# Will this change to a Trainium2 kernel pass its check?

The kernel runs 3 model parts in a row (lintf, moonenc, read2) on the 8 cores of one Trainium2 chip. It is written with Tile and Bass and kept as a source tree under src/, which a build step joins into one file. The check builds it, runs it in the instruction-level simulator with the race detector on, and compares the outputs with a reference. The source before the change passes.

## The change

~~~diff
--- a/src/lintf/front.py
+++ b/src/lintf/front.py
@@ -75,5 +75,9 @@
     with exchange.meet(e, [e.sb("mix_r")]) as cc:
         n = section(e, loads, n)
         exchange.scatter(cc, e.sb("mix_r")[:], e.sb("mixT")[:], "R p (S t) -> S p R t")
+        with e.tc.tile_critical(name="probe", done={(e.sem("probe"), 1): []}):
+            for k in range(1, 9):
+                e.pool.wait_ge(cc.sems[0].sem, 2 * k)
+            e.pool.nop().then_inc(e.sem("probe"), 1)
     return n
 
~~~

## Review

The diff adds a critical section named probe after exchange.scatter in src/lintf/front.py, with waits on cc.sems[0].sem from the pool engine. What do the surrounding lines of front.py say about the exchange, its order and the tiles mix_r and mixT?

~~~text
$ cat -n src/lintf/front.py | sed -n '1,80p'
1	from concourse import mybir
2	from src.common import evac, exchange, stream, warm
3	from src.lintf import attend, norm_in, project, qkv
4	def section(e, loads, n):
5	    s, sb = e.sem, e.sb
6	    done = {
7	        (s("in_vec"), 2): [sb(k)[:] for k in ("ga", "ba", "bq", "bk")],
8	        (s("in_ln"), 12): [sb("in_st")[:]],
9	        (s("in_rstd"), 12): [sb("power")[:]],
10	        (s("in_hn"), 6): [sb("in_mv")[:], *(sb(f"x{g}")[:] for g in range(3))],
11	        (s("in_tp"), 3): [sb(f"hn{i}")[:] for i in range(6)],
12	        (s("in_hT_v"), 2): [e.pairs[0][:], sb("vec")[:]], (s("in_hT_a"), 3): [e.pairs[0][:], sb("vec")[:]],
13	        (s("in_qk_ps"), 3): [sb("wq")[:], sb("wk")[:]],
14	        (s("in_v_ps"), 3): [sb("hT")[:], sb("wv")[:]],
15	        (s("in_xb"), 1): [sb("x_own")[:], sb("row")[:], sb("xb")[:]],
16	        (s("in_elu"), 6): [sb("vec")[:]],
17	        (s("in_qk"), 3): [sb("elu0")[:], sb("elu1")[:], sb("vec")[:], e.pairs[0][:], e.pairs[3][:]],
18	        (s("in_v"), 3): [sb("bv")[:], e.pairs[0][:], e.pairs[3][:]],
19	        (s("in_s_ps"), 12): [sb("qz")[:], sb("kT")[:]],
20	        (s("in_s0"), 6): [e.pairs[2][:], sb("mask3")[:]], (s("in_s1"), 6): [e.pairs[2][:], sb("mask3")[:]],
21	        (s("in_mix"), 3): [*(sb(f"sT{g}{h}")[:] for g in (0, 1) for h in (0, 1)), sb("vaug")[:]],
22	        (s("in_mixn"), 9): [sb("den")[:]],
23	        (s("in_mix_tp"), 3): [sb("mixn")[:]],
24	        (s("in_mixT"), 3): [sb("mixT")[:], e.pairs[1][:]],
25	        (s("in_spare"), 1): [sb("spare")[:]],
26	    }
27	    with e.tc.tile_critical(name="lintf_front", done=done):
28	        e.pool.memset(sb("vaug")[:, :, :, 64:65], 1.0).then_inc(s("in_one"), 1)
29	        e.pool.memset(sb("qz")[:], 0.0).then_inc(s("in_one"), 1)
30	        for eng in (e.pe, e.dve):
31	            eng.wait_ge(s("in_one"), 2)
32	        e.sp.wait_ge(s("in_qk_ps"), 1)
33	        n = stream.feed(e, done, loads, n)
34	        warm.claim(e, done, 7)
35	        warm.fill(e, 7, 20)
36	        evac.table(e, mybir.ActivationFunctionType.Exp).then_inc(s("in_spare"), 1)
37	        norm_in.stats(e, 0)
38	        norm_in.stats(e, 1)
39	        norm_in.vectors(e, 0)
40	        for i in range(2, 6):
41	            norm_in.normalize(e, i - 2)
42	            norm_in.stats(e, i)
43	        norm_in.normalize(e, 4)
44	        norm_in.normalize(e, 5)
45	        norm_in.vectors(e, 1)
46	        project.prepare(e)
47	        norm_in.flip(e, 0)
48	        norm_in.evacuate(e, 0)
49	        norm_in.flip(e, 1)
50	        norm_in.evacuate(e, 1)
51	        warm.fill(e, 7, 5)
52	        qkv.project(e, 0)
53	        qkv.soften(e, 0)
54	        qkv.activate(e, 0)
55	        norm_in.flip(e, 2)
56	        norm_in.evacuate(e, 2)
57	        qkv.project(e, 1)
58	        qkv.soften(e, 1)
59	        qkv.activate(e, 1)
60	        qkv.project(e, 2)
61	        qkv.soften(e, 2)
62	        attend.scores(e, 0)
63	        qkv.activate(e, 2)
64	        attend.scores(e, 1)
65	        attend.mix(e, 0)
66	        attend.scores(e, 2)
67	        attend.turn(e, 0)
68	        attend.mix(e, 1)
69	        attend.turn(e, 1)
70	        attend.mix(e, 2)
71	        attend.turn(e, 2)
72	        warm.fill(e, 7, 10, last=True)
73	    return n
74	def run(e, loads, n):
75	    with exchange.meet(e, [e.sb("mix_r")]) as cc:
76	        n = section(e, loads, n)
77	        exchange.scatter(cc, e.sb("mix_r")[:], e.sb("mixT")[:], "R p (S t) -> S p R t")
78	    return n
~~~

Lines 74 to 78 show the scatter of mixT into mix_r inside exchange.meet, and section() before it; they do not show what cc.sems is. Where do exchange, cc.sems and probe occur in src/?

~~~text
$ grep -rnE 'exchange|\bsems\b|probe|scatter|\.meet\(' src
src/common/env.py:1:from src.common import arena, sems
src/common/env.py:7:        self.base, self.placed, self.sems = nc.sbuf_base + 31 & ~31, {}, {}
src/common/env.py:15:        name = sems.OF.get(name, name)
src/common/env.py:16:        if name not in self.sems:
src/common/env.py:17:            self.sems[name] = self.tc.alloc_semaphore(name)
src/common/env.py:18:        return self.sems[name]
src/common/exchange.py:2:def meet(e, outs, sems=1, stream=None):
src/common/exchange.py:3:    return e.tc.collective(replica_groups=ALL, shared_outs=[o[:] for o in outs], sems=sems, stream=stream)
src/common/exchange.py:5:    n = cc.remote_dma_broadcast_einops(out, src, remote_sem=cc.sems[slot], repeat=pattern)
src/common/exchange.py:6:    cc.wait_inc(cc.sems[slot], n, acquire=[out])
src/common/exchange.py:7:def scatter(cc, out, src, pattern, slot=0, block=False):
src/common/exchange.py:8:    n = cc.remote_dma_broadcast_einops(out, src, remote_sem=cc.sems[slot], rearrange=pattern)
src/common/exchange.py:9:    cc.wait_inc(cc.sems[slot], n, acquire=[out], block_collective=block)
src/moonenc/handover.py:2:from src.common import evac, exchange, warm
src/moonenc/handover.py:14:    with exchange.meet(e, [sb("m_hT_all")], stream="features") as cc:
src/moonenc/layer.py:2:from src.common import evac, exchange, stream, warm
src/moonenc/layer.py:23:    with exchange.meet(e, [sb("m_mix_r")]) as cc:
src/moonenc/layer.py:52:        exchange.scatter(cc, sb("m_mix_r")[:], sb("m_mixT")[:], "R p (S t) -> S p R t", block=True)
src/moonenc/layer.py:71:    with exchange.meet(e, [got]) as cc:
src/moonenc/layer.py:94:            exchange.gather(cc, got[:], out[:], "R p f -> S p R f")
src/moonenc/layer.py:99:    exchange.gather(cc, e.sb("m_hT_all")[:].rearrange("p c (r t) -> p c r t", r=8), e.sb("m_hT")[:], "R p c t -> S p c R t")
src/read2/run.py:1:from src.common import exchange
src/read2/run.py:5:    with exchange.meet(e, [sb("r_hidT_all")]) as cc:
src/read2/run.py:7:        exchange.gather(cc, sb("r_hidT_all")[:], sb("r_hidT")[:], "R p m t -> S p R m t")
src/read2/run.py:11:    with exchange.meet(e, [sb("r_o"), sb("r_mls"), y0_all], sems=3) as cc:
src/read2/run.py:12:        exchange.gather(cc, y0_all[:, :], sb("y0")[:], "R p c -> S (R p) c", slot=2)
src/read2/run.py:16:        exchange.gather(cc, sb("r_mls")[:], sb("r_ml")[:], "R p k -> S p R k", slot=1)
src/read2/run.py:17:        exchange.gather(cc, sb("r_o")[:], sb("r_send")[:], "R p f -> S p R f")
src/lintf/mlp.py:2:from src.common import exchange, pipe, stream
src/lintf/mlp.py:40:    with exchange.meet(e, [sb("yr0"), sb("yr1")], sems=2) as cc:
src/lintf/mlp.py:47:            exchange.scatter(cc, sb(f"yr{k}")[:], sb(f"yT{k}")[:], "R p S c t -> S p R c t", slot=k)
src/lintf/project.py:2:from src.common import evac, exchange, norms, pipe, stream, warm
src/lintf/project.py:61:    with exchange.meet(e, [sb("h2T_a0"), sb("h2T_a1")], sems=2) as cc:
src/lintf/project.py:76:            exchange.gather(cc, sb(f"h2T_a{k}")[:], sb("h2T")[:, k], "R p c t -> S p R c t", slot=k)
src/lintf/front.py:2:from src.common import evac, exchange, stream, warm
src/lintf/front.py:75:    with exchange.meet(e, [e.sb("mix_r")]) as cc:
src/lintf/front.py:77:        exchange.scatter(cc, e.sb("mix_r")[:], e.sb("mixT")[:], "R p (S t) -> S p R t")
~~~

exchange.py lines 5 to 9 pass cc.sems[slot] as remote_sem and then call cc.wait_inc with acquire. Where does the library define collective, wait_inc, remote_dma_broadcast_einops and tile_critical?

~~~text
$ grep -rnE 'def (collective|wait_inc|remote_dma_broadcast_einops|tile_critical|remote_dma_broadcast|alloc_semaphore|wait_ge|nop)\b|class .*(Collective|Critical)' lib/concourse
(library or docs, not printed)
~~~

The grep pointed to lib/concourse/tile.py lines 603, 727, 952 and 2266, and to tile_rust.pyi line 849. What does TileCollectiveContext do with its semaphores and with wait_inc, and which objects does sems hold?

~~~text
$ cat -n lib/concourse/tile.py | sed -n '603,682p'
(library or docs, not printed)
~~~

Lines 603 to 682 say that a collective takes its sems from a ring of semaphores that the TileContext holds, and that the ready signal waits by value; they do not show the slot's attributes. What do the lines after them say of wait_inc's value and of the type behind cc.sems?

~~~text
$ cat -n lib/concourse/tile.py | sed -n '683,760p'
(library or docs, not printed)
~~~

Lines 683 to 760 say that for a slot of sems the marker of wait_inc itself executes nothing by default and becomes a Pool wait with block_collective=True, and that cs will gain inc; the handle type is bass.CollectiveSemaphoreHandle. What do the library sources say of how the race detector treats a wait that more than one increment can meet?

~~~text
$ grep -rnE '[Ss]emaphore race|[Ss]em(aphore)?_?[Rr]ace|SemaphoreRace|ambiguous|can meet|different increments|SemRace' lib/concourse
(library or docs, not printed)
~~~

race_detector.pyi line 42 was pointed to, and an ambiguous count appears in cube_alltoall.py line 342. Which pages in docs speak of critical sections, done maps, semaphore races and broadcast increments?

~~~text
$ grep -rnE 'tile_critical|done=|[Ss]emaphore race|race detector|SemaphoreRace|remote_sem|wait_inc' docs
(library or docs, not printed)
~~~

docs/trainium-docs/programming-models/02-tile.md lines 118 to 160 and 328 to 330 were pointed to. The probe lists its own semaphore and touches no tensor. What do lines 166 to 190 require of a kernel that waits inside a section?

~~~text
$ cat -n docs/trainium-docs/programming-models/02-tile.md | sed -n '166,206p'
(library or docs, not printed)
~~~

Item 10 on line 177 is about a section whose body waits for earlier ordinary code: it names a NoSync dependency, or in some cases a barrier, against the section being issued too early and hanging. Does src/schedule.py fix the Pool order around run of front.py, the scatter and the probe section?

~~~text
$ cat -n src/schedule.py | sed -n '1,30p'
1	from concourse import bass, mybir
2	from src.common import arena, consts, stream
3	from src.common.env import Env
4	from src.lintf import front, mlp, plan as lintf, project
5	from src.moonenc import handover, layer, plan as moonenc
6	from src.read2 import plan as read2, run as read2_run
7	def run(tc, ins, outs):
8	    e = Env(tc, ins, outs)
9	    nc, table = tc.nc, read2.table(ins)
10	    y0_all = nc.dram_tensor("y0_all", [768, 1024], arena.BF)
11	    with nc.sbuf_tensor("arena", [128, arena.SIZE], mybir.dt.uint8), tc.manual_schedule():
12	        consts.build(e)
13	        n = stream.section(e, lintf.first(ins), 0, "load_first")
14	        n = stream.section(e, lintf.vectors(ins), n, "load_vectors", e.act)
15	        own = nc.sync.partition_id() * 96
16	        nc.sync.dma_start(e.sb("x_own")[:], ins["lintf_x"][bass.ds(own, 96), :])
17	        n = stream.section(e, lintf.residual(ins), n, "load_residual")
18	        n = front.run(e, [*lintf.middle(ins), *table[:2]], n)
19	        consts.table(e)
20	        n = project.run(e, [*lintf.late(ins), *moonenc.small(ins)], n, (0, 5))
21	        n = mlp.run(e, [*moonenc.up(ins, 0), *moonenc.bias(ins), *moonenc.qkv(ins, 0), *table[2:6]], n)
22	        handover.run(e, (5, 7))
23	        consts.moon(e)
24	        n = layer.attention(e, [*moonenc.out(ins, 0), *moonenc.down(ins, 0), *table[6:10]], n, (12, 2))
25	        n = layer.block(e, 0, e.sb("y0"), [*moonenc.qkv(ins, 1), *moonenc.out(ins, 1), *read2.gains(ins), *table[10:12]], n, (14, 3), (17, 8))
26	        n = layer.attention(e, [*moonenc.up(ins, 1), *moonenc.down(ins, 1)], n, (25, 0))
27	        n = layer.block(e, 1, e.sb("m_x"), [*read2.gate(ins), *read2.down(ins)], n, (25, 3), (28, 2))
28	        read2_run.before(e)
29	        read2_run.after(e, y0_all, outs)
30	        nc.sync.dma_start(outs[2][:, :], e.sb("r_out")[:])
~~~

schedule.py line 11 puts the whole kernel, front.run on line 18 included, in manual_schedule() with no engines named, so by 02-tile.md lines 184 and 208 Pool keeps written order under the default scheduler and the probe follows the scatter. The Tile wrapper is unread; tile.py line 952 was pointed to by an earlier grep. What does the wrapper return as n?

~~~text
$ cat -n lib/concourse/tile.py | sed -n '952,1026p'
(library or docs, not printed)
~~~

tile.py line 1009 returns the trigger's remote_sem_inc() as n, and line 988 passes the 8 core numbers of the chip, with remote_sem, to _touch; the increment per sender was not shown. The rule for a wait that more than one increment can meet is still open. cube_alltoall.py line 342 was pointed to earlier as speaking of a count within reach of a portion of one trigger. What does the text around it say of waits that a part of the increments can pass, and is it a rule of the race detector?

~~~text
$ cat -n lib/concourse/kernels/custom_comms/cube_alltoall.py | sed -n '326,356p'
(library or docs, not printed)
~~~

The comment on cube_alltoall.py lines 341 and 342 says that the rows of in_ go last in each phase, because with them first, at 128 cores, the next writer of in_ would wait for a count within reach of a portion of one trigger; they do not state the detector's rule for counts, so that hazard stays open. No placement, tile or bank is named in the probe. Hazards weighed: Pool order, partial counts on a shared collective slot, the slot's later use, and the listed probe count. Which of them does the run of the changed kernel show?

## Verdict

1. The change adds section probe after the scatter in front.py: Pool waits for 2, 4, up to 16 on cc.sems[0].sem, then a nop adds 1 to probe. The section touches no tensor.
2. Before, exchange.py line 9 announced n with wait_inc, block false, so the marker executed nothing (tile.py lines 745 and 746) and later accesses of mix_r waited for the announced arrivals.
3. Pool order: 02-tile.md line 177 warns that a section without a NoSync dependency, or in some cases a barrier, can be issued before the earlier ordinary code that its body waits for. schedule.py line 11 wraps the kernel in manual_schedule without engines, so under the default scheduler the send is issued ahead of probe on Pool. A hang by reordering is unlikely.
4. Count at the end: tile.py line 1009 returns remote_sem_inc(), and the increment per sender was not shown. A total of 16 is likely but unproved; a smaller total would hang. Open, weighed as low.
5. Later collectives on the slot: tile.py line 605 says that ready signals issue on the Pool queue; with the written order of schedule.py, this core's next ready signal likely stands behind probe. Reuse is likely harmless.
6. Done count: the nop adds exactly the listed 1.
7. Partial counts weigh most. Each core runs the same scatter, and nothing read orders the increments of different senders. A wait below the total can likely be met before every sender has arrived, by whichever come first. The detector's rule was not found, but SemaphoreRace exists (race_detector.pyi line 42). A semaphore race is likely.

Forecast: semaphore race.

## The check

~~~text
tile_stack_lintf_moonenc_read2.py: 38 modules, 1355 lines
E   concourse.bass_interp.WorkerRaceCondition: Worker process crashed during simulation: 4 (exit code 1)
E   Worker 4 raised bass_rust.SemaphoreRace: Pool (I-731) waits for semaphore $114 collective_0_88 >= 2, which can be met by core 7 (I-722) (incremented it to 2) and also by core 3 (I-722) (incremented it to 4): on hardware the wait may pass after either.
1 failed
~~~

## Finding the cause

The run ended in SemaphoreRace on worker 4: the Pool wait for collective_0_88 at 2 or more can be met by core 7 (value 2) or core 3 (value 4), so a core likely adds 2. Do other workers in check.log report the same wait, and is any other wait value or increment named?

~~~text
$ grep -rnE 'SemaphoreRace|RaceCondition|waits for semaphore|incremented it|deadlock' check.log
29:bass_rust.SemaphoreRace: Pool (I-731) waits for semaphore $114 collective_0_88 >= 2, which can be met by core 7 (I-722) (incremented it to 2) and also by core 3 (I-722) (incremented it to 4): on hardware the wait may pass after either.
43:E   concourse.bass_interp.WorkerRaceCondition: Worker process crashed during simulation: 4 (exit code 1)
44:E   Worker 4 raised bass_rust.SemaphoreRace: Pool (I-731) waits for semaphore $114 collective_0_88 >= 2, which can be met by core 7 (I-722) (incremented it to 2) and also by core 3 (I-722) (incremented it to 4): on hardware the wait may pass after either.
~~~

Line 29 of check.log, from worker 4, is the one report, and it names the first wait of the loop, for 2; further wait values are not named there. Cores 7 and 3 brought the count to 2 and to 4, so each likely added 2. Does a single wait for 16, the highest count of the loop, leave no count that a part of the senders can meet?

The message names a Pool wait for collective_0_88 at 2 or more that core 7, raising it to 2, or core 3, raising it to 4, can meet. The wait is the first round (k = 1) of the loop that the change added in run of src/lintf/front.py, over wait_ge(cc.sems[0].sem, 2 * k). exchange.py line 8 sends with that semaphore as remote_sem. The two reported counts are 2 and 4, so an increment is likely 2, and the message says that the wait may pass after either. The rounds k = 2 to 7 wait for 4 to 14 and likely have the same fault. If each of 8 cores adds 2, the total is 8 times 2, so 16, and that count needs every sender.

~~~diff
--- a/src/lintf/front.py
+++ b/src/lintf/front.py
@@ -76,8 +76,7 @@
         n = section(e, loads, n)
         exchange.scatter(cc, e.sb("mix_r")[:], e.sb("mixT")[:], "R p (S t) -> S p R t")
         with e.tc.tile_critical(name="probe", done={(e.sem("probe"), 1): []}):
-            for k in range(1, 9):
-                e.pool.wait_ge(cc.sems[0].sem, 2 * k)
+            e.pool.wait_ge(cc.sems[0].sem, 16)
             e.pool.nop().then_inc(e.sem("probe"), 1)
     return n
 
~~~

The kernel likely passes: Pool waits once for 16, a count that needs all 8 senders at 2 each, so no part of them can meet it. If this core's own send does not add 2, the total stays below 16 and the run deadlocks on collective_0_88 instead.

~~~text
tile_stack_lintf_moonenc_read2.py: 38 modules, 1354 lines
Relative error of output 0 in the simulator: 3.109e-03
Relative error of output 1 in the simulator: 3.564e-03
Relative error of output 2 in the simulator: 8.972e-03
1 passed
~~~

## Why

In run of src/lintf/front.py, the probe section made Pool wait on cc.sems[0].sem for 2, 4 and so on up to 16, while exchange.scatter sends mixT into mix_r with that semaphore as remote_sem. The check raised SemaphoreRace on worker 4: the wait for collective_0_88 at 2 or more could be met by core 7, which raised it to 2, and also by core 3, which raised it to 4. With the loop replaced by one wait for 16, the check passed. The runs do not isolate the waits for 4 to 14: the report names only the wait for 2, and the patch removed all of these together. In these runs, a Pool wait on the scatter's semaphore failed where either of two cores could meet its count, while one wait for 16 held, as did the source without the probe.

Read before the verdict: src/lintf/front.py:1-80, lib/concourse/tile.py:603-682, lib/concourse/tile.py:683-760, docs/trainium-docs/programming-models/02-tile.md:166-206, src/schedule.py:1-30, lib/concourse/tile.py:952-1026, lib/concourse/kernels/custom_comms/cube_alltoall.py:326-356.
